# Will this change to a Trainium2 kernel pass its check?

The kernel runs 3 model parts in a row (pythia, gemma, granited) on the 8 cores of one Trainium2 chip. It is written with Tile and Bass and kept as a source tree under src/, which a build step joins into one file. The check builds it, runs it in the instruction-level simulator with the race detector on, and compares the outputs with a reference. The source before the change passes.

## The change

~~~diff
--- a/src/common/exchange.py
+++ b/src/common/exchange.py
@@ -12,6 +12,7 @@
     buffers: dict
     arrivals: int
     counted: bool = False
+    wait: bool = False
     @property
     def slots(self):
         return self.arrivals + (IN_FLIGHT if self.counted else 0)
@@ -21,9 +22,9 @@
         self.sent = []
         self.seen = []
         self.windows = 0
-    def open(self, name, buffers, slots, counted=False):
+    def open(self, name, buffers, slots, counted=False, wait=False):
         self.windows += 1
-        return Window(self, name, buffers, slots, counted)
+        return Window(self, name, buffers, slots, counted, wait)
     def settle(self, left=0):
         while len(self.sent) > left:
             self.wait_sent(0)
@@ -36,13 +37,20 @@
         window.cc.wait_inc(slot, n, acquire_for_writing=[source], block_collective=True)
         window.free_sent.append(slot)
 class Window:
-    def __init__(self, exchange, name, buffers, slots, counted):
+    def __init__(self, exchange, name, buffers, slots, counted, wait):
         self.exchange, self.counted = exchange, counted
         every = [b[:] for b in buffers]
         sems = RING if exchange.windows == 1 else slots
-        with exchange.tc.collective(replica_groups=GROUP, sems=sems, shared_outs=every, stream=name) as cc:
-            cc.wait_entry_barrier(synchronizes=every)
-        self.cc, self.free, self.free_sent = cc, list(cc.sems)[-slots:], []
+        self.block = exchange.tc.collective(replica_groups=GROUP, sems=sems, shared_outs=every, stream=name)
+        self.cc = self.block.__enter__()
+        self.free, self.free_sent = list(self.cc.sems)[-slots:], []
+        if wait:
+            self.cc.wait_entry_barrier(synchronizes=every)
+            self.close()
+    def close(self):
+        if self.block:
+            self.block.__exit__(None, None, None)
+            self.block = None
     def slot(self):
         return self.free.pop(0)
     def sent_slot(self):
@@ -59,6 +67,7 @@
         inc = self.cc.remote_dma_broadcast_einops(
             out, in_, remote_sem=recv, local_sem=sent, sizes=sizes or None, **{form: pattern}
         )
+        self.close()
         self.exchange.seen.append(self.cc.wait_inc(recv, inc, acquire=[out]).ins)
         if self.counted:
             n = self.exchange.nc.gpsimd.remote_dma_broadcast_local_sem_inc
--- a/src/common/program.py
+++ b/src/common/program.py
@@ -48,5 +48,5 @@
         for buffer, (area, shape) in spec.buffers.items():
             self.t[buffer] = self.shelf(area).tile(buffer, shape, BF16, align=DMA_ALIGN)
         tiles = [*(self.t[buffer] for buffer in spec.buffers), *others]
-        setattr(self, name, self.exchange.open(f"{self.owner}_{name}", tiles, spec.slots, spec.counted))
+        setattr(self, name, self.exchange.open(f"{self.owner}_{name}", tiles, spec.slots, spec.counted, spec.wait))
 
--- a/src/gemma/loads.py
+++ b/src/gemma/loads.py
@@ -66,7 +66,7 @@
     yield gains(L)
     for g, tiles in enumerate(GATE_UP):
         for n in range(len(tiles)):
-            yield gate_up(L, g, n, per=(1, 2, 4)[g], pace=(6, 3, 6)[g])
+            yield gate_up(L, g, n, per=(1, 2, 5)[g], pace=3 if (g, n) == (1, 0) else 6)
     for late in range(2):
         for n in range(CORES // 2):
             yield w_down(L, late, n)
--- a/src/gemma/plan.py
+++ b/src/gemma/plan.py
@@ -19,7 +19,8 @@
     "w_gu0a": area(0, 9, "p_outb", "r0c"),
     "w_gu0b": area(9, 9, "p_outb", "r0c"),
     "w_gu0c": area(18, 9, "p_outb", "r0c"),
-    "w_gu1": area(28.5, 27, "p_tail", "r0e"),
+    "w_gu1a": area(28.5, 13.5, "p_tail", "r0e"),
+    "w_gu1b": area(42, 13.5, "p_tail", "r0e"),
     "w_gu2a": area(127.5, 7.5, "p_tail", "r1d"),
     "w_gu2b": area(142.5, 4.5, "p_tail", "r1d"),
     "w_gu2c": area(135, 7.5, "g_attn", "r1d"),
@@ -71,7 +72,7 @@
     "short_beside": banks(3, 1, "g_d0", "r2e"),
 }
 GATE_UP = (
-    ((0, 6, "w_gu0a"), (6, 12, "w_gu0b"), (12, 18, "w_gu0c")), ((0, 18, "w_gu1"),),
+    ((0, 6, "w_gu0a"), (6, 12, "w_gu0b"), (12, 18, "w_gu0c")), ((0, 9, "w_gu1a"), (9, 18, "w_gu1b")),
     ((0, 5, "w_gu2a"), (5, 8, "w_gu2b"), (8, 13, "w_gu2c"), (13, 18, "w_gu2d")),
 )
 SCRATCH = {
@@ -85,7 +86,7 @@
     "pair": Spec({
         "kv_all": ("kv_all", [P, NCH, 2, 2, TC]),
         "x_rows": ("x_rows", [P, NCH, DS]),
-    }, arrivals=2 * NCH, counted=True),
+    }, arrivals=2 * NCH, counted=True, wait=True),
     "rows": Spec({
         "recv_o0": ("recv_o0", [P, CORES, DS]),
         "h2T0": ("h2T0", [P, 1, CORES, DS]),
--- a/src/gemma/stage_attention.py
+++ b/src/gemma/stage_attention.py
@@ -20,11 +20,11 @@
     "load": lambda L: L.loads.some(1),
 }
 STEPS = """
-load rows tq0 qe0 tx10 xe10 tx11 xe11 tx12 xe12 k1 rk0 v1 tk0 ke0 kve1 kvx1 s0 th0 qa1 mm0 ex0 xr0 xr1 xr2 pn0 tp0 pe0 q1 a0 me0
+load load load load rows tq0 qe0 tx10 xe10 tx11 xe11 tx12 xe12 k1 rk0 v1 tk0 ke0 kve1 kvx1 s0 th0 qa1 mm0 ex0 xr0 xr1 xr2 pn0 tp0 pe0 q1 a0 me0
 rs2 rp2 rq1 o00 od00 o01 oc01 o02 od02 o03 oc03 px00 o04 od04 o05 oc05 o06 od06 o07 oc07 px01 add_one_to_gains
 tx20 xe20 tx21 xe21 tx22 xe22 enter_j tx30 xe30 k2 tx31 xe31 v2 kve2 kvx2 sq3 tx32 xe32 xr3 enter_k rk1 tq1 qe1 qa2 tk1 ke1
-q2 rq2 k3 ap0 ya0 yg0 rs3 rp3 v3 kve3 kvx3 ts0 ra0 rb0 s1 th1 x10 yc0 tq2 qe2 qa3 mm1 ex1 tz0 rc0 rd0 q3 rq3 enter_o h0
-th20 he0 hx0 late rk2 tk2 ke2 pn1 tp1 pe1 tq3 qe3 s2 th2 a1 me1 mm2 ex2 o10 od10 o11 oc11 o12 od12 o13 oc13 px10 pn2 tp2 pe2
+q2 rq2 k3 ap0 ya0 yg0 rs3 rp3 v3 kve3 kvx3 ts0 ra0 rb0 s1 th1 x10 yc0 tq2 qe2 qa3 mm1 ex1 rk2 q3 tz0 rc0 rd0 tk2 ke2 pn1 tp1 pe1 h0
+th20 he0 hx0 rq3 enter_o late tq3 qe3 s2 th2 a1 me1 mm2 ex2 o10 od10 o11 oc11 o12 od12 o13 oc13 px10 pn2 tp2 pe2
 o14 od14 o15 oc15 a2 me2 o16 od16 o17 oc17 px11 rk3 tk3 ke3 o20 od20 o21 oc21 o22 od22 o23 oc23 px20
 o24 od24 o25 oc25 o26 od26 o27 oc27 px21 s3 th3 mm3 ex3 pn3
 enter_mid w0 load_third g0 tp3 pe3 u0 gm0 a3 me3 w1 g1 ap1 ya1 yg1 u1 gm1 ts1 ra1 rb1 x11 yc1 o30 od30 o31 oc31 tz1 rc1 rd1
@@ -34,8 +34,10 @@
 """
 LAST = ("ts ra rb x1 yc", "tz rc rd h", "th2 he hx")
 def last_norms(L, n):
-    for name in LAST[n].split():
+    for name in LAST[n].split() if n < 3 else ():
         TABLE[name](L, NCH - 1)
+    if n == 3:
+        L.exchange.settle_key(("x1t", NCH - 1))
 def enter_j(L):
     for c in range(3):
         L.exchange.settle_key(("x_rows", c))
@@ -45,10 +47,10 @@
     L.arena.enter("g_k")
 def enter_o(L):
     L.arena.enter("g_o")
-    L.loads.until("gate_up23")
 def load_third(L):
-    section = L.loads.until("w_down00")
+    section = L.loads.until("gate_up23")
     L.stream.hold_section(section, L.h2_arrived, "leave the DMA engines to the exchanges of the first chunk")
+    L.loads.until("w_down00")
 def enter_mid(L):
     for c in range(NCH):
         L.exchange.settle_key(("kv", c))
--- a/src/granited/plan.py
+++ b/src/granited/plan.py
@@ -47,6 +47,6 @@
         yield name, (f"gathered{n}", shape)
 WINDOWS = {
     "gathers0": Spec(dict(gathered(0, "mix xm hid xa")), 11, counted=True),
-    "gathers1": Spec(dict(gathered(1, "last")), 4, counted=True),
+    "gathers1": Spec(dict(gathered(1, "last")), 4, counted=True, wait=True),
 }
 
--- a/src/granited/stage_decoder.py
+++ b/src/granited/stage_decoder.py
@@ -9,8 +9,8 @@
 from src.granited.residual import Residual, first_x
 LN_EXP, TANH = "natural_log_exp_and_others", "gelu_apprx_tanh_and_others"
 INPUT = (
-    "D00 Z0 D01 X00 g_d1 L2 D02 Z1 D03 X01 g_d2 L3 Z2 rope D04 D05 X02 g_d3 D06 D07 X03 P g_rows L4 keys0 keys1 keys2 keys3 "
-    "r0a L1 U00 S0 U01 G0 N0 F0 P r0s V00 V01 M0 U10 U11 G1 V10 V11 M1 U20 U21 G2 begin first Y0"
+    "D00 Z0 D01 X00 g_d1 L2 D02 Z1 D03 X01 g_d2 L3 Z2 rope D04 D05 X02 g_d3 Z3 D06 D07 X03 g_rows keys0 keys1 keys2 keys3 "
+    "r0a U00 S0 U01 G0 N0 F0 P r0s V00 V01 M0 U10 U11 G1 V10 V11 M1 U20 U21 G2 begin first loads_behind L5 Y0"
 )
 ORDERS = (
     "kv q score r0b open0 L3 soft V20 turn mix r0c L1 tanh V21 M2 U30 U31 G3 V30 input out "
--- a/src/pythia/stage_out.py
+++ b/src/pythia/stage_out.py
@@ -6,7 +6,7 @@
 from src.pythia.config import D, HW, MIX_TILES, NT
 from src.pythia.plan import REGIONS, SPLIT
 SCRIPT = (
-    "m0 s0 m1 s1 r0 g0 gain m2 s2 r1 g1 early m3 half s3 r2 g2 m4 load s4 r3 g3 m5 load s5 r4 g4 m6 s6 r5 g5 m7 s7 m8 s8 m9 s9 tail load load load r6 g6 "
+    "m0 s0 m1 s1 r0 g0 gain m2 s2 r1 g1 early m3 half s3 r2 g2 m4 load s4 r3 g3 m5 load s5 r4 g4 m6 s6 r5 g5 m7 s7 m8 s8 m9 s9 tail load r6 g6 "
     "tx00 tx01 xe00 xe01 sq0 tx02 xe02 rs0 rp0 k0 v0 kve0 kvx0 sq1 exp qa0 q0 sq2 r7 g7 rq0 rs1 rp1 r8 r9 g9"
 )
 def load_residual(L):
~~~

## Review

The diff keeps each collective block open until the first broadcast unless the window has wait=True, and it splits w_gu1 into two tiles. The first question, from the hunk in src/common/exchange.py, is how windows, slots, the entry barrier and the waits are set before the change.

~~~text
$ cat -n src/common/exchange.py | sed -n '1,80p'
1	from typing import NamedTuple
2	import concourse.bass as bass
3	from concourse.libnrt import PhysicalAddress, get_dma_mask_from_physical, logical_to_physical_core_id
4	from src.common.names import CORES, ENG, GROUP
5	from src.common.order import no_dep
6	GATHER = "R p f -> S p R f"
7	SCATTER = "R p S f -> S p R f"
8	RING = 64
9	IN_FLIGHT = 6
10	DMA_ENGINES = 16
11	class Spec(NamedTuple):
12	    buffers: dict
13	    arrivals: int
14	    counted: bool = False
15	    @property
16	    def slots(self):
17	        return self.arrivals + (IN_FLIGHT if self.counted else 0)
18	class Exchange:
19	    def __init__(self, tc):
20	        self.tc, self.nc = tc, tc.nc
21	        self.sent = []
22	        self.seen = []
23	        self.windows = 0
24	    def open(self, name, buffers, slots, counted=False):
25	        self.windows += 1
26	        return Window(self, name, buffers, slots, counted)
27	    def settle(self, left=0):
28	        while len(self.sent) > left:
29	            self.wait_sent(0)
30	    def settle_key(self, key):
31	        for i in reversed(range(len(self.sent))):
32	            if self.sent[i][4] == key:
33	                self.wait_sent(i)
34	    def wait_sent(self, i):
35	        window, slot, n, source, _ = self.sent.pop(i)
36	        window.cc.wait_inc(slot, n, acquire_for_writing=[source], block_collective=True)
37	        window.free_sent.append(slot)
38	class Window:
39	    def __init__(self, exchange, name, buffers, slots, counted):
40	        self.exchange, self.counted = exchange, counted
41	        every = [b[:] for b in buffers]
42	        sems = RING if exchange.windows == 1 else slots
43	        with exchange.tc.collective(replica_groups=GROUP, sems=sems, shared_outs=every, stream=name) as cc:
44	            cc.wait_entry_barrier(synchronizes=every)
45	        self.cc, self.free, self.free_sent = cc, list(cc.sems)[-slots:], []
46	    def slot(self):
47	        return self.free.pop(0)
48	    def sent_slot(self):
49	        if not self.counted:
50	            return None
51	        self.exchange.settle(IN_FLIGHT - 1)
52	        return self.free_sent.pop() if self.free_sent else self.slot()
53	    def gather(self, out, in_, pattern, key=None, **sizes):
54	        self._broadcast("repeat", out, in_, pattern, key, sizes)
55	    def scatter(self, out, in_, pattern, key=None, **sizes):
56	        self._broadcast("rearrange", out, in_, pattern, key, sizes)
57	    def _broadcast(self, form, out, in_, pattern, key, sizes):
58	        sent, recv = self.sent_slot(), self.slot()
59	        inc = self.cc.remote_dma_broadcast_einops(
60	            out, in_, remote_sem=recv, local_sem=sent, sizes=sizes or None, **{form: pattern}
61	        )
62	        self.exchange.seen.append(self.cc.wait_inc(recv, inc, acquire=[out]).ins)
63	        if self.counted:
64	            n = self.exchange.nc.gpsimd.remote_dma_broadcast_local_sem_inc
65	            self.exchange.sent.append((self, sent, n, in_, key))
66	        else:
67	            self.exchange.seen.append(self.cc.last_trigger.ins)
68	    def send(self, moves_of, engines, out, source, arrivals, key=None):
69	        sent, recv = self.sent_slot(), self.slot()
70	        ends = set()
71	        for arm in self.exchange.tc.SwitchCoreId([ENG.Pool], n=128):
72	            rank = arm.logical % CORES
73	            moves = moves_of(rank)
74	            self.cc.remote_dma_fused(transfers_to(arm, moves, recv.sem, engines), local_sem=sent)
75	            ends.add(len(moves) * engines)
76	            if arrivals(rank):
77	                self.cc.wait_inc(recv, arrivals(rank), acquire=[out])
78	        (end,) = ends
79	        self.exchange.sent.append((self, sent, end, source, key))
80	    def to_pair(self, halves, mine, key=None):
~~~

Lines 43-44 wait on the entry barrier inside the block at opening; the change keeps that wait for wait=True windows alone, and send at lines 68-79 does not close. First hazard: buffers of remote cores written before they are free. Which library lines decide what happens when no explicit entry wait is issued?

~~~text
$ grep -rnE 'entry_barrier|def collective|_barrier_waited|synchronizes' lib/concourse
(library or docs, not printed)
~~~

The grep pointed to lib/concourse/tile.py lines 938 to 1416 and 2266: the remote operations appear to take the entry wait once themselves, and the collective definition is at 2266. The question, from the block.__enter__ call in the diff, is what __enter__ does to semaphores.

~~~text
$ cat -n lib/concourse/tile.py | sed -n '2322,2401p'
(library or docs, not printed)
~~~

Those lines hold the docstring of _collective_alloc: it takes slots, starts the barrier and sees to a wait ahead of the block's first operation in each basic block; nesting is said to be unsupported so far, so a second opened window before the first broadcast is a refusal hazard. What do the lines around the alloc enforce on nesting?

~~~text
$ cat -n lib/concourse/tile.py | sed -n '2266,2323p'
(library or docs, not printed)
~~~

From the window(...) hunk in src/common/program.py and the nesting rule just named: where in src are windows opened, and where does each window's gather, scatter or send stand?

~~~text
$ grep -rnE '\.window\(|Spec\(|\.(gather|scatter|send|to_pair)\(|exchange\.open|def window|collective\(|wait_inc\(|\bsems\b' src
src/pythia/plan.py:47:WINDOWS = {"out_window": Spec({"got": ("got", [P, NT, D])}, Columns.arrivals(REGIONS), counted=True)}
src/gemma/plan.py:85:    "pair": Spec({
src/gemma/plan.py:89:    "rows": Spec({
src/gemma/plan.py:93:    "late": Spec({
src/gemma/plan.py:97:    "end0": Spec({"recv0": ("recv0", [P, CORES, DS])}, 5, counted=True),
src/gemma/plan.py:98:    "end1": Spec({f"recv{c}": (f"recv{c}", [P, CORES, DS]) for c in range(1, NCH)}, 12, counted=True),
src/gemma/attention.py:5:def window(c):
src/gemma/stage_down.py:22:    L.layout.scatter(L.end1 if c else L.end0, L.t[f"recv{c}"][:, 2 * n : 2 * n + 2, :], part[:], ("part", number))
src/gemma/stage_down.py:48:        L.layout.gather(L.end0, rows_at(L, c), L.o_mine[:, c, :])
src/gemma/qkv.py:36:    L.pair.to_pair(halves, L.kv_mine[:, c].rearrange("p m f -> p (m f)"), ("kv", c))
src/gemma/oproj.py:23:    L.layout.scatter(L.late if c else L.rows, L.t[f"recv_o{c}"][:, blocks, :], L.part_o[c][:, blocks, :], ("part_o", c))
src/gemma/oproj.py:91:    (L.late if c else L.rows).gather(out, L.x1t[c][:], GATHER, ("x1t", c))
src/common/rows.py:27:        window.scatter(out, parts, "R (S i) b f -> S (R i) b f", key)
src/common/rows.py:33:        window.gather(out, mine, "R (b i) f -> S (R i) b f", b=CORES)
src/common/rows.py:35:        window.send(lambda rank: [
src/common/columns.py:23:            "s": lambda k: self.chunks[k].scatter(),
src/common/columns.py:25:            "g": lambda k: self.chunks[k].region.gather(),
src/common/columns.py:36:        columns.window.gather(self.every.rearrange("p (r c) -> p r c", c=c), self.mine[:, 0:c], GATHER, self.mine_key)
src/common/columns.py:58:        self.region.columns.window.scatter(self.got, src, SCATTER, ("columns_part", self.n))
src/common/exchange.py:11:class Spec(NamedTuple):
src/common/exchange.py:36:        window.cc.wait_inc(slot, n, acquire_for_writing=[source], block_collective=True)
src/common/exchange.py:42:        sems = RING if exchange.windows == 1 else slots
src/common/exchange.py:43:        with exchange.tc.collective(replica_groups=GROUP, sems=sems, shared_outs=every, stream=name) as cc:
src/common/exchange.py:45:        self.cc, self.free, self.free_sent = cc, list(cc.sems)[-slots:], []
src/common/exchange.py:62:        self.exchange.seen.append(self.cc.wait_inc(recv, inc, acquire=[out]).ins)
src/common/exchange.py:77:                self.cc.wait_inc(recv, arrivals(rank), acquire=[out])
src/common/exchange.py:81:        self.send(lambda rank: [
src/common/exchange.py:85:        self.send(lambda rank: [(rank, *part) for part in parts_of(rank)], 1, out, source, lambda rank: parts, key)
src/common/program.py:51:        setattr(self, name, self.exchange.open(f"{self.owner}_{name}", tiles, spec.slots, spec.counted))
src/granited/layer.py:15:        getattr(self, window).gather(self.t[name][:], src, pattern, key, **sizes)
src/granited/layer.py:18:        return self.gather(name, src, key, "R (i m) f -> S (R i) m f", m=CORES)
src/granited/plan.py:49:    "gathers0": Spec(dict(gathered(0, "mix xm hid xa")), 11, counted=True),
src/granited/plan.py:50:    "gathers1": Spec(dict(gathered(1, "last")), 4, counted=True),
src/granited/attend.py:72:    L.mix = L.gather("mix", mt[:].rearrange("p t b -> p (t b)"), "mt")
src/granited/stage_decoder.py:36:    L.x = L.residual.send("xm", out_proj(L, l))[:]
src/granited/stage_decoder.py:38:    L.x = L.residual.send("xa", L.y)[:]
src/granited/stage_decoder.py:73:    L.gather("last", o[:].rearrange("b q t -> b (q t)"), "o")
~~~

Line 2284 of lib/concourse/tile.py asserts that no block is open; the src grep put openings at src/common/program.py line 51, gemma's windows in src/gemma/plan.py, and the x1t gather at src/gemma/oproj.py line 91. From the plan hunks: which areas, scratch tiles and neighbours hold x1t, w_gu1a, w_gu1b and the window buffers, and until which mark?

~~~text
$ cat -n src/gemma/plan.py | sed -n '7,86p'
7	    "w_v": area(102, 4.5, "p_out", "g_k"),
8	    "w_q": area(106.5, 9, "p_out", "g_k"),
9	    "w_o": area(115.5, 9, "p_out", "g_mid"),
10	    "rotary": area(124.5, 2, "p_out", "g_mid"),
11	    "gain_row": area(152.5, 4.5, "p_out", "p_outb"),
12	    "gain_a": area(157, 4.5, "p_out", "g_k"),
13	    "kv_all": area(161.5, 4, "p_out", "g_mid"),
14	    "mask": area(165.5, 0.75, "p_out", "g_o"),
15	    "tables": area(166.25, 3.25, "p_out", "g_d2"),
16	    "x_rows": area(169.5, 2.25, "p_out", "g_d2"),
17	    "sums": area(171.75, 2.75, "p_out", "r2e"),
18	    "xT_first": area(188.5, 4.5, "p_out", "p_tail"),
19	    "w_gu0a": area(0, 9, "p_outb", "r0c"),
20	    "w_gu0b": area(9, 9, "p_outb", "r0c"),
21	    "w_gu0c": area(18, 9, "p_outb", "r0c"),
22	    "w_gu1": area(28.5, 27, "p_tail", "r0e"),
23	    "w_gu2a": area(127.5, 7.5, "p_tail", "r1d"),
24	    "w_gu2b": area(142.5, 4.5, "p_tail", "r1d"),
25	    "w_gu2c": area(135, 7.5, "g_attn", "r1d"),
26	    "w_gu2d": area(58, 7.5, "g_o", "r1d"),
27	    "kv_mine": area(55.5, 2, "p_tail", "g_o"),
28	    "q_work": area(152.5, 4, "p_tail", "g_o"),
29	    "junk": area(147.5, 5, "p_tail", "g_k"),
30	    "xT": area(57.5, 9, "g_attn", "g_k"),
31	    "h2T0": area(66.5, 4.5, "g_attn", "g_last"),
32	    "h2T": area(77.5, 13.5, "g_o", "r1d"),
33	    "qT": area(71, 2, "g_attn", "g_o"),
34	    "kT": area(73, 2, "g_attn", "g_o"),
35	    "a_work": area(174.5, 14, "g_attn", "g_d2"),
36	    "recv_o0": area(193, 4.5, "g_attn", "g_mid"),
37	    "recv_o1": area(95.5, 4.5, "g_o", "g_mid"),
38	    "recv_o2": area(100, 4.5, "g_o", "g_mid"),
39	    "recv_o3": area(91, 4.5, "g_o", "g_late"),
40	    "part_o0": area(188.5, 4.5, "g_attn", "g_late"),
41	    "part_o1": area(106.5, 4.5, "g_o", "g_late"),
42	    "small": area(198.5, 8.25, "g_attn", "r2e"),
43	    "act0": area(147.5, 1, "g_mid", "g_last"),
44	    "act1": area(148.5, 1.5, "g_rows", "r1d"),
45	    "hid0": area(55.5, 2.25, "g_mid", "g_d3"),
46	    "hid1": area(95.5, 6.75, "g_rows", "r2e"),
47	    "w_down00": area(150.5, 10.25, "g_mid", "g_d0"),
48	    "w_down01": area(116, 10.25, "g_late", "g_d1"),
49	    "w_down02": area(95.5, 10.25, "g_late", "g_d2"),
50	    "w_down03": area(105.75, 10.25, "g_last", "g_d3"),
51	    "w_down10": area(36.5, 10.25, "r1a", "r2e"),
52	    "w_down11": area(127.5, 10.25, "r1e", "r2e"),
53	    "w_down12": area(137.75, 10.25, "r1e", "r2e"),
54	    "w_down13": area(77.5, 10.25, "r1e", "r2e"),
55	    "recv0": area(188.5, 4.5, "g_last", "r0a"),
56	    "recv1": area(46.75, 4.5, "r1b", "r2e"),
57	    "recv2": area(51.25, 4.5, "r1b", "r2e"),
58	    "recv3": area(91, 4.5, "r1b", "r2e"),
59	    "part0": area(193, 4.5, "g_d0", "r0a"),
60	    "part1": area(58, 4.5, "r1e", "r2e"),
61	    "o_mine": area(174.5, 2.25, "g_rows", "r2e"),
62	    "work": area(176.75, 3.5, "g_rows", "r2e"),
63	    "rows1": area(161.5, 4.5, "r2a", "r2e"),
64	    "rows2": area(62.5, 4.5, "r2a", "r2e"),
65	    "rows3": area(16, 4.5, "r2a", "r2e"),
66	    "acc": banks(0, 4, "p_out", "g_last"),
67	    "turned": banks(4, 2, "p_out", "g_last"),
68	    "short": banks(6, 2, "p_out", "g_last"),
69	    "acc_beside": banks(0, 2, "g_d0", "r2e"),
70	    "turned_beside": banks(2, 1, "g_d0", "r2e"),
71	    "short_beside": banks(3, 1, "g_d0", "r2e"),
72	}
73	GATE_UP = (
74	    ((0, 6, "w_gu0a"), (6, 12, "w_gu0b"), (12, 18, "w_gu0c")), ((0, 18, "w_gu1"),),
75	    ((0, 5, "w_gu2a"), (5, 8, "w_gu2b"), (8, 13, "w_gu2c"), (13, 18, "w_gu2d")),
76	)
77	SCRATCH = {
78	    "junk": {"junk": 1}, "q_work": {"by_cos": 1, "by_sin": 1, "rotated": 4},
79	    "a_work": {
80	        "s": 2, "prob": 2, "probT": 2, "mix_mine": 2, "yg": 2, "junk_y": 1, "h2": 1, "h2_left": 1, "x1t": 3,
81	        "neg_max": 3, "sums": 3, "inv": 3, "st": 4, "su": 4, "r1": 4, "r2": 4,
82	    },
83	}
84	WINDOWS = {
85	    "pair": Spec({
86	        "kv_all": ("kv_all", [P, NCH, 2, 2, TC]),
~~~

The plan showed that rows holds recv_o0 and h2T0 from g_attn, that w_gu1a and w_gu1b cover the old w_gu1 bytes exactly (28.5+13.5=42, 42+13.5=55.5), and x1t has 3 scratch slots. In the script kvx1 now falls inside the open rows block. Does the switch code near line 2572, found by the earlier lib grep, refuse an open block?

~~~text
$ cat -n lib/concourse/tile.py | sed -n '2530,2609p'
(library or docs, not printed)
~~~

Lines 2559-2573 assert that the body waited for its entry barrier and hold a second refusal, for a switch on the partition id in which a core can skip that wait; those lines held no refusal of a foreign switch. Open hazards: x1t slot reuse, areas left at g_o with moved steps, the load order, granited's input. From the stage_attention hunk: how do the steps and last_norms use these areas?

~~~text
$ cat -n src/gemma/stage_attention.py | sed -n '1,80p'
1	from src.common.names import BF16, P
2	from src.common.order import run_script
3	from src.gemma import attention, oproj, qkv
4	from src.gemma import stage_up as up
5	from src.gemma.config import MJ, NCH, TC
6	from src.gemma.stage_down import open_first
7	from src.gemma.tables import add_one_to_gains, alloc_rows, take_x_rows
8	TABLE = {
9	    "sq": qkv.step_sq, "rs": qkv.step_rs, "rp": qkv.step_rp, "tx": qkv.step_tx, "xe": qkv.step_xe, "k": qkv.step_k,
10	    "v": qkv.step_v, "kve": qkv.step_kve, "kvx": qkv.step_kvx, "rk": qkv.step_rk, "qa": qkv.step_qa,
11	    "q": qkv.step_q, "rq": qkv.step_rq, "tk": qkv.step_tk, "tq": qkv.step_tq, "ke": qkv.step_ke, "qe": qkv.step_qe,
12	    "s": attention.step_s, "th": attention.step_th, "mm": attention.step_mm, "ex": attention.step_ex,
13	    "pn": attention.step_pn, "tp": attention.step_tp, "pe": attention.step_pe, "a": attention.step_a,
14	    "me": attention.step_me, "o": oproj.step_o, "od": oproj.step_od, "oc": oproj.step_oc, "px": oproj.step_px,
15	    "ap": oproj.step_ap, "ya": oproj.step_ya, "yg": oproj.step_yg, "ts": oproj.step_ts, "ra": oproj.step_ra,
16	    "rb": oproj.step_rb, "x1": oproj.step_x1, "yc": oproj.step_yc, "tz": oproj.step_tz, "rc": oproj.step_rc,
17	    "rd": oproj.step_rd, "h": oproj.step_h, "th2": oproj.step_th2, "he": oproj.step_he, "hx": oproj.step_hx,
18	    "w": up.step_w, "u": up.step_u, "g": up.step_g, "gm": up.step_gm,
19	    "add_one_to_gains": add_one_to_gains, "xr": take_x_rows, "rows": lambda L: L.open_window("rows"), "late": lambda L: L.open_window("late"),
20	    "load": lambda L: L.loads.some(1),
21	}
22	STEPS = """
23	load rows tq0 qe0 tx10 xe10 tx11 xe11 tx12 xe12 k1 rk0 v1 tk0 ke0 kve1 kvx1 s0 th0 qa1 mm0 ex0 xr0 xr1 xr2 pn0 tp0 pe0 q1 a0 me0
24	rs2 rp2 rq1 o00 od00 o01 oc01 o02 od02 o03 oc03 px00 o04 od04 o05 oc05 o06 od06 o07 oc07 px01 add_one_to_gains
25	tx20 xe20 tx21 xe21 tx22 xe22 enter_j tx30 xe30 k2 tx31 xe31 v2 kve2 kvx2 sq3 tx32 xe32 xr3 enter_k rk1 tq1 qe1 qa2 tk1 ke1
26	q2 rq2 k3 ap0 ya0 yg0 rs3 rp3 v3 kve3 kvx3 ts0 ra0 rb0 s1 th1 x10 yc0 tq2 qe2 qa3 mm1 ex1 tz0 rc0 rd0 q3 rq3 enter_o h0
27	th20 he0 hx0 late rk2 tk2 ke2 pn1 tp1 pe1 tq3 qe3 s2 th2 a1 me1 mm2 ex2 o10 od10 o11 oc11 o12 od12 o13 oc13 px10 pn2 tp2 pe2
28	o14 od14 o15 oc15 a2 me2 o16 od16 o17 oc17 px11 rk3 tk3 ke3 o20 od20 o21 oc21 o22 od22 o23 oc23 px20
29	o24 od24 o25 oc25 o26 od26 o27 oc27 px21 s3 th3 mm3 ex3 pn3
30	enter_mid w0 load_third g0 tp3 pe3 u0 gm0 a3 me3 w1 g1 ap1 ya1 yg1 u1 gm1 ts1 ra1 rb1 x11 yc1 o30 od30 o31 oc31 tz1 rc1 rd1
31	h1 o32 od32 o33 oc33 px30 th21 he1 hx1 o34 od34 o35 oc35 o36 od36 o37 oc37 px31 w2 g2 u2 gm2 w3 g3 ap2 ya2 yg2 enter_late
32	u3 gm3 ts2 ra2 rb2 x12 w4 g4 yc2 tz2 rc2 rd2 h2 u4 gm4 th22 he2 hx2 w5 g5 u5 gm5 early w6 g6 u6 gm6 w7 g7 u7 gm7
33	w8 g8 u8 gm8 ap3 enter_last ya3 yg3 open_end
34	"""
35	LAST = ("ts ra rb x1 yc", "tz rc rd h", "th2 he hx")
36	def last_norms(L, n):
37	    for name in LAST[n].split():
38	        TABLE[name](L, NCH - 1)
39	def enter_j(L):
40	    for c in range(3):
41	        L.exchange.settle_key(("x_rows", c))
42	    L.arena.enter("g_j")
43	def enter_k(L):
44	    L.exchange.settle_key(("x_rows", 3))
45	    L.arena.enter("g_k")
46	def enter_o(L):
47	    L.arena.enter("g_o")
48	    L.loads.until("gate_up23")
49	def load_third(L):
50	    section = L.loads.until("w_down00")
51	    L.stream.hold_section(section, L.h2_arrived, "leave the DMA engines to the exchanges of the first chunk")
52	def enter_mid(L):
53	    for c in range(NCH):
54	        L.exchange.settle_key(("kv", c))
55	    L.arena.enter("g_mid")
56	    L.hid = {0: L.place("hid0", [P, MJ, 1, TC], BF16)}
57	def enter_late(L):
58	    L.arena.enter("g_late")
59	    for key in ("w_down01", "w_down02"):
60	        L.loads.until(key)
61	def enter_last(L):
62	    for c in (2, 3):
63	        L.exchange.settle_key(("part_o", c))
64	    L.arena.enter("g_last")
65	    L.loads.until("w_down03")
66	TABLE.update({
67	    "warm": lambda L, n: L.consts.warm_up(L.acc([P, 512]), n), "enter_j": enter_j, "enter_k": enter_k, "enter_o": enter_o, "enter_mid": enter_mid, "load_third": load_third, "enter_late": enter_late,
68	    "enter_last": enter_last,
69	})
70	def first_steps(L, y0):
71	    L.x = y0
72	    step = lambda do: lambda *numbers: do(L, *numbers)
73	    steps = {name: step(TABLE[name]) for name in "tx xe sq rs rp k v kve kvx qa q rq".split()}
74	    return {**steps, "exp": lambda: L.nc.scalar.preload_act_table_set("exp_and_others")}
75	def run(L, others):
76	    alloc_rows(L)
77	    L.qT = L.place("qT", [P, 2, NCH, TC], BF16)
78	    L.kT = L.place("kT", [P, 2, NCH, TC], BF16)
79	    run_script(STEPS, {**TABLE, **others, "open_end": open_first}, L, nc=L.nc)
~~~

The x1t gather was printed at src/gemma/oproj.py line 91 and the diff settles the key ("x1t", NCH - 1) in last_norms for n == 3. The question is which tiles the steps tz, rc, rd, h and hx allocate, write and send, and whether the settled send is issued before that settle.

~~~text
$ cat -n src/gemma/oproj.py | sed -n '14,93p'
14	        L.exchange.settle_key(("part_o", c - 2))
15	        L.part_o[c] = L.place(f"part_o{c % 2}", [P, CORES, DS], BF16)
16	    return L.part_o[c]
17	def step_od(L, c, b):
18	    L.nc.vector.tensor_copy(o_part(L, c)[:, b, :], L.ps_y[c, b][:])
19	def step_oc(L, c, b):
20	    L.nc.scalar.copy(o_part(L, c)[:, b, :], L.ps_y[c, b][:])
21	def step_px(L, c, half):
22	    blocks = slice(4 * half, 4 * half + 4)
23	    L.layout.scatter(L.late if c else L.rows, L.t[f"recv_o{c}"][:, blocks, :], L.part_o[c][:, blocks, :], ("part_o", c))
24	def row_sum(L, sums):
25	    total = L.turned([P, 1], F32)
26	    L.layout.row_sums(total, sums)
27	    return total
28	def row_mean(L, r, total):
29	    mean_plus_eps(L.nc, r[:], total[:], D, EPS)
30	def power(L, r):
31	    inverse_root_pool(L.nc, r[:], r[:], L.consts.columns[-0.5][:])
32	def step_ap(L, c):
33	    L.ps_sum[c] = L.short([P, DS])
34	    L.layout.add_parts(L.ps_sum[c], L.t[f"recv_o{c}"])
35	def step_ya(L, c):
36	    L.st_mine[0, c] = L.scratch("st", [P, 1], F32)
37	    junk = L.scratch("junk_y", [P, DS], BF16)
38	    square_sum(L.nc, junk[:], L.ps_sum[c][:], L.st_mine[0, c][:])
39	def step_yg(L, c):
40	    L.yg[c] = L.scratch("yg", [P, DS], F32)
41	    L.nc.vector.tensor_tensor(L.yg[c][:], L.ps_sum[c][:], L.gains[:, 0, :], ALU.mult)
42	def step_ts(L, c):
43	    L.total[0, c] = row_sum(L, L.st_mine[0, c])
44	def step_ra(L, c):
45	    L.r1[c] = L.scratch("r1", [P, 1], F32)
46	    row_mean(L, L.r1[c], L.total[0, c])
47	def step_rb(L, c):
48	    power(L, L.r1[c])
49	def step_x1(L, c):
50	    L.nc.vector.scalar_tensor_tensor(
51	        L.x1[:, c, :], L.yg[c][:], L.r1[c][:], L.x_rows[:, c, :], ALU.mult, ALU.add
52	    )
53	def step_yc(L, c):
54	    L.st_mine[1, c] = L.scratch("su", [P, 1], F32)
55	    junk = L.scratch("junk_y", [P, DS], BF16)
56	    square_sum(L.nc, junk[:], L.x1[:, c, :], L.st_mine[1, c][:])
57	def step_tz(L, c):
58	    L.total[1, c] = row_sum(L, L.st_mine[1, c])
59	def step_rc(L, c):
60	    L.r2[c] = L.scratch("r2", [P, 1], F32)
61	    row_mean(L, L.r2[c], L.total[1, c])
62	def step_rd(L, c):
63	    power(L, L.r2[c])
64	def step_h(L, c):
65	    L.h2[c] = L.scratch("h2", [P, DS], BF16)
66	    L.nc.vector.scalar_tensor_tensor(
67	        L.h2[c][:], L.x1[:, c, :], L.r2[c][:], L.gains[:, 1, :], ALU.mult, ALU.mult
68	    )
69	    L.h2_left[c] = L.scratch("h2_left", [P, 2, CORES, ROWS], BF16)
70	    left = L.h2[c][:, 2 * P :].rearrange("p (m o f) -> p m o f", m=2, o=1)
71	    own = L.layout.own_block[:].rearrange("p (m b f) -> p m b f", m=1, f=1)
72	    shape = [P, 2, CORES, ROWS]
73	    L.nc.vector.tensor_tensor(
74	        L.h2_left[c][:], left.to_broadcast(shape), own.to_broadcast(shape), ALU.mult
75	    )
76	def step_th2(L, c):
77	    tp = L.ps_h[c] = L.turned([P, 2, P])
78	    transposes(L.nc, [(tp[:, j, :], L.h2[c][:, j * P : (j + 1) * P]) for j in range(2)], L.ident[:])
79	    left = L.ps_left[c] = L.short([P, 2, ROWS])
80	    for m in range(2):
81	        product(L.nc, left[:, m, :], L.h2_left[c][:, m].rearrange("p b f -> p (b f)"), L.layout.row_of[:])
82	def step_he(L, c):
83	    L.exchange.settle_key(("x1t", c - 3))
84	    L.x1t[c] = L.scratch("x1t", [P, DS], BF16)
85	    L.nc.scalar.copy(L.x1t[c][:, : 2 * P], L.ps_h[c][:].rearrange("p j t -> p (j t)"))
86	    L.x1t_ready[c] = L.nc.scalar.copy(
87	        L.x1t[c][:, 2 * P :], L.ps_left[c][:].rearrange("p m i -> p (m i)")
88	    )
89	def step_hx(L, c):
90	    out = L.h2T[:, c - 1] if c else L.h2T0[:, 0]
91	    (L.late if c else L.rows).gather(out, L.x1t[c][:], GATHER, ("x1t", c))
92	def h2_tile(L, k, late):
93	    b, j = divmod(k, 2)
~~~

Besides gemma, the diff gives granited gathers1 wait=True and adds Z3, loads_behind and L5 to INPUT while dropping L4, L1 and one P. The question is what these tokens issue, where gathers0 and gathers1 are opened relative to the first gather, and which area each load needs.

~~~text
$ cat -n src/granited/stage_decoder.py | sed -n '1,80p'
1	from src.common.handover import Output
2	from src.common.names import BF16
3	from src.common.order import behind, run_script, see_all
4	from src.common.pe import copy_in_turn, transposes
5	from src.granited.attend import mix, scores, softmax, turn
6	from src.granited.config import B, LAYERS
7	from src.granited.mlp import down_proj, gate_up, gather_hid, out_proj
8	from src.granited.project import alloc_keys, prep_keys, project_kv, project_q
9	from src.granited.residual import Residual, first_x
10	LN_EXP, TANH = "natural_log_exp_and_others", "gelu_apprx_tanh_and_others"
11	INPUT = (
12	    "D00 Z0 D01 X00 g_d1 L2 D02 Z1 D03 X01 g_d2 L3 Z2 rope D04 D05 X02 g_d3 D06 D07 X03 P g_rows L4 keys0 keys1 keys2 keys3 "
13	    "r0a L1 U00 S0 U01 G0 N0 F0 P r0s V00 V01 M0 U10 U11 G1 V10 V11 M1 U20 U21 G2 begin first Y0"
14	)
15	ORDERS = (
16	    "kv q score r0b open0 L3 soft V20 turn mix r0c L1 tanh V21 M2 U30 U31 G3 V30 input out "
17	    "r0d L8 V31 M3 U40 U41 G4 V40 V41 M4 gate_up silu r0e L6 U50 U51 G5 V50 V51 M5 U60 U61 G6 down send ahead "
18	    "next0 next1 next2 next3 V60 V61 M6",
19	    "r1a L6 W1 kv q score r1b L2 O soft U70 turn mix r1c L2 tanh U71 G7 V70 V71 M7 out r1d L2 U80 U81 G8 V80 V81 M8 "
20	    "gate_up silu r1e W1 L4 D10 D11 X10 D20 D21 X20 D30 D31 X30 down send ahead next0 next1 next2 next3",
21	    "r2a open1 W1 L2 kv q score r2b W1 L3 soft D12 turn mix tanh D13 X11 D22 D23 X21 D32 D33 X31 r2c L2 out "
22	    "D14 D15 X12 D24 D25 X22 D34 D35 X32 r2d gate_up silu D16 D17 X13 D26 D27 X23 D36 D37 X33 S1 N1 F1 "
23	    "r2e down last S2 N2 F2 S3 N3 F3 stores_behind Y1 Y2 Y3",
24	)
25	def begin(L, y):
26	    L.nc.scalar.preload_act_table_set(LN_EXP)
27	    L.tables.take_x(y)
28	    L.residual = Residual(L)
29	def wait_behind(L, engine, inst):
30	    behind(L.tc, engine.nop().ins, inst.ins, "leave the DMA engines to the gather")
31	def open_window(L, n, before):
32	    L.open_window(f"gathers{n}", *(before.place() if n else ()))
33	    if n:
34	        before.use(L.gathers1)
35	def out(L, l):
36	    L.x = L.residual.send("xm", out_proj(L, l))[:]
37	def send(L, l):
38	    L.x = L.residual.send("xa", L.y)[:]
39	def ahead(L):
40	    alloc_keys(L)
41	    L.nc.scalar.preload_act_table_set(LN_EXP)
42	def run(L, before):
43	    for l, order in enumerate((INPUT + " " + ORDERS[0], *ORDERS[1:])):
44	        names = [f"r{l}{part}" for part in "abcde"] + "g_d1 g_d2 g_d3 g_rows r0s".split()
45	        stages = {name: (lambda stage: lambda: L.arena.enter(stage))(name) for name in names}
46	        run_script(order, {
47	            **stages, **before.words(), "L": lambda n: L.w.some(n),
48	            "loads_behind": lambda: wait_behind(L, L.nc.sync, L.arrived),
49	            "exchange_behind": lambda: wait_behind(L, L.nc.gpsimd, L.arrived),
50	            "stores_behind": lambda: wait_behind(L, L.nc.sync, L.nc.gpsimd.nop()),
51	            "begin": lambda: begin(L, before.y), "open": lambda n: open_window(L, n, before),
52	            "w": lambda *digits: L.consts.warm_up(L.bank("warming"), int("".join(map(str, digits)))),
53	            "keys": lambda n: (n or alloc_keys(L), prep_keys(L, l, n)), "next": lambda n: prep_keys(L, l + 1, n),
54	            "rope": lambda: L.tables.rope(L.psum()), "first": lambda: first_x(L),
55	            "kv": lambda: project_kv(L, l), "q": lambda: project_q(L, l), "score": lambda: scores(L, l),
56	            "soft": lambda: softmax(L, l), "turn": lambda: turn(L, l), "mix": lambda: mix(L, l),
57	            "tanh": lambda: L.nc.scalar.preload_act_table_set(TANH), "input": lambda: L.residual.load(L.tables.x_own),
58	            "out": lambda: out(L, l), "gate_up": lambda: gate_up(L, l), "silu": lambda: gather_hid(L, l),
59	            "ahead": lambda: ahead(L), "down": lambda: down_proj(L, l), "send": lambda: send(L, l),
60	            "last": lambda: last(L, L.residual.last(L.y)),
61	        }, nc=L.nc)
62	    see_all(L.tc, L.nc.sync, [*L.stream.seen, *L.exchange.seen])
63	    y = Output(L, [L.t["last"]])
64	    y.store(slice(None), y.tiles[0][:].rearrange("b r n -> b (r n)"), by_all=True, queue=L.nc.scalar)
65	    L.exchange.settle()
66	def last(L, res):
67	    nc = L.nc
68	    o = L.small("osb", [B, 128, 2], BF16)
69	    for t in range(2):
70	        ps = L.ring("products", [B, 128], BF16)
71	        transposes(nc, [(ps[:], res[:, 32 * t : 32 * t + 32])], L.ident[:])
72	        copy_in_turn(nc, t + 1)(o[:, :, t], ps[:])
73	    L.gather("last", o[:].rearrange("b q t -> b (q t)"), "o")
~~~

Lines 12-13 hold P and L4 around g_rows; L is defined at line 47, and P comes with before.words(); loads_behind waits on L.arrived. With IN_FLIGHT 6 the sends x1t1, x1t2 and x1t3 likely remain open at g_d3. From the stage_down gathers printed by the earlier grep: what do the words P, Z, D, X, N and F issue and settle?

~~~text
$ cat -n src/gemma/stage_down.py | sed -n '1,80p'
1	from src.common.handover import Output
2	from src.common.names import ALU, BF16, CORES, F32, P
3	from src.common.norms import square_sum
4	from src.common.pe import accumulate, copy_in_turn
5	from src.gemma.config import DS, MJ, NCH, TC
6	from src.gemma.oproj import power, row_mean, row_sum
7	from src.gemma.stage_up import late_words
8	PARTS = 4
9	def project_down(L, c, b):
10	    nc = L.nc
11	    if b % 2 == 0:
12	        L.pieces += 1
13	        L.exchange.settle_key(("part", L.pieces - PARTS))
14	        L.part[c, b // 2] = L.pieces, L.place(f"part{min(c, 1)}", [P, 2, DS], BF16, bufs=PARTS)
15	    ps = L.acc([P, DS])
16	    columns = slice(b % 2 * DS, (b % 2 + 1) * DS)
17	    late, n = min(c, 1), max(c - 1, 0)
18	    accumulate(nc, ps[:], [(L.hid[late][:, k, n, :], L.w_down[late, b // 2][:, k, columns]) for k in range(MJ)])
19	    copy_in_turn(nc, b)(L.part[c, b // 2][1][:, b % 2, :], ps[:])
20	def exchange_piece(L, c, n):
21	    number, part = L.part[c, n]
22	    L.layout.scatter(L.end1 if c else L.end0, L.t[f"recv{c}"][:, 2 * n : 2 * n + 2, :], part[:], ("part", number))
23	def sum_rows(L, c):
24	    nc = L.nc
25	    L.ps_y2[c] = L.short([P, DS])
26	    L.layout.add_parts(L.ps_y2[c], L.t[f"recv{c}"])
27	    if c == 0:
28	        L.o_mine = L.place("o_mine", [P, NCH, DS], BF16)
29	    L.st_mine[2, c] = L.shelf("work").tile("ss2", [P, 1], F32, bufs=2)
30	    squares = L.shelf("work").tile("squares", [P, DS], BF16, bufs=2)
31	    square_sum(nc, squares[:], L.ps_y2[c][:], L.st_mine[2, c][:])
32	    L.y2[c] = L.shelf("work").tile("y2", [P, DS], F32, bufs=2)
33	    nc.vector.tensor_tensor(L.y2[c][:], L.ps_y2[c][:], L.gains[:, 2, :], ALU.mult)
34	def row_norm(L, c):
35	    total = row_sum(L, L.st_mine[2, c])
36	    r3 = L.shelf("work").tile("r3", [P, 1], F32, bufs=2)
37	    row_mean(L, r3, total)
38	    power(L, r3)
39	    L.nc.vector.scalar_tensor_tensor(
40	        L.o_mine[:, c, :], L.y2[c][:], r3[:], L.x1[:, c, :], ALU.mult, ALU.add
41	    )
42	def rows_at(L, c):
43	    return L.t[f"rows{c}"] if c else L.y.tiles[0]
44	def finish(L, c):
45	    if c:
46	        L.layout.send_to_root(L.end_rows, rows_at(L, c)[:], L.o_mine[:, c, :])
47	    else:
48	        L.layout.gather(L.end0, rows_at(L, c), L.o_mine[:, c, :])
49	def store(L, c):
50	    tile = rows_at(L, c)
51	    Output(L, [tile]).store(slice(c * TC, (c + 1) * TC), tile[:].rearrange("t b f -> t (b f)"))
52	def open_first(L):
53	    L.y = Output.place(L, ["y1"], [P, CORES, DS])
54	    L.open_window("end0", *L.y.tiles)
55	def begin(L):
56	    L.beside, L.pieces = "_beside", 0
57	def settle_parts(L):
58	    L.exchange.settle()
59	class Beside:
60	    def __init__(self, L, last_norms):
61	        self.L, self.last_norms = L, last_norms
62	    @property
63	    def y(self):
64	        return self.L.y
65	    def words(self):
66	        step = lambda do: lambda *numbers: do(self.L, *numbers)
67	        return {
68	            "D": step(project_down), "X": step(exchange_piece), "S": step(sum_rows), "N": step(row_norm),
69	            "F": step(finish), "Y": step(store), "P": step(settle_parts), "O": step(lambda L: L.open_window("end1")),
70	            "W": step(lambda L, n: L.loads.some(n)), "Z": step(self.last_norms), **late_words(step),
71	        }
72	    def place(self):
73	        return [self.L.tile(f"rows{c}", [P, CORES, DS], BF16, f"rows{c}") for c in range(1, NCH)]
74	    def use(self, window):
75	        self.L.end_rows = window
~~~

Lines 57-58 make P a full settle, so dropping P before g_rows leaves x1t1 and x1t2 open past keys0, while Z3 settles x1t3. X00 follows the opening of end0, O opens end1 and open0 opens gathers0, with no second opening printed before the first broadcast of each. Which granited tiles, opened at g_d3, g_rows or r0a, lie on 174.5 to 188.5, where a_work held x1t until g_d2?

~~~text
$ cat -n src/granited/plan.py | sed -n '1,52p'
1	from src.common.arena import area, banks
2	from src.common.exchange import Spec
3	from src.common.names import CORES, P
4	from src.granited.config import B
5	AREAS = {
6	    "gathered0": area(166.25, 5, "r0b", "r2e"),
7	    "gathered1": area(102.5, 4, "r2a", "r2e"),
8	    "table32": area(76.25, 0.75, "g_mid", "r2e"),
9	    "consts": area(71, 5.25, "g_mid", "r2e"),
10	    "kt": area(180.25, 8.25, "g_d3", "r2a"),
11	    "small": area(188.5, 8.5, "r0s", "r2e"),
12	    "products": banks(4, 4, "g_d0", "r2e"),
13	    "keys": banks(4, 4, "g_d0", "r2e"),
14	    "warming": banks(0, 1, "r1a", "r2e"),
15	}
16	PAGES = {
17	    "g_d1": {0: "k0 150.5 k1 154.5"},
18	    "g_d2": {0: "kv 118.5 q0 122.5 q1 66.5"},
19	    "g_rows": {0: "v0 102.5 v1 106.5 o0 110.5 o1 114.5"},
20	    "r0a": {0: "gu0 150.5"},
21	    "r0b": {0: "gu1 118.5 d0 161.5 d1 66.5"},
22	    "r0c": {0: "gu2 102.5"},
23	    "r0d": {0: "gu3 0 d2 8 d3 12", 1: "k0 16 k1 20 kv 24 q0 110.5 q1 114.5"},
24	    "r0e": {1: "v0 150.5 v1 154.5 o0 118.5 o1 122.5 gu0 102.5 gu1 0"},
25	    "r1a": {1: "gu2 8 gu3 16 d0 161.5 d1 66.5 d2 28.5 d3 32.5"},
26	    "r1b": {2: "k0 110.5 k1 114.5"},
27	    "r1c": {2: "kv 150.5 q0 154.5"},
28	    "r1d": {2: "q1 118.5 v0 122.5"},
29	    "r1e": {2: "v1 24 o0 0 o1 4 gu0 8"},
30	    "r2a": {2: "gu1 110.5 gu2 28.5"},
31	    "r2b": {2: "gu3 150.5 d0 106.5 d1 118.5"},
32	    "r2c": {2: "d2 122.5 d3 24"},
33	}
34	LAST_USE = {"kv": "a", "q": "a", "v": "b", "o": "c", "gu": "d", "d": "e"}
35	def pages(stage):
36	    for l, words in PAGES[stage].items():
37	        words = words.split()
38	        yield from ((l, key, float(at)) for key, at in zip(words[::2], words[1::2]))
39	for stage in PAGES:
40	    for l, key, at in pages(stage):
41	        tag = key.rstrip("0123456789")
42	        last = (f"r{l - 1}e" if l else "g_rows") if tag == "k" else f"r{l}{LAST_USE[tag]}"
43	        AREAS[f"{key}_{l}"] = area(at, 8 if tag == "gu" else 4, stage, last)
44	def gathered(n, names):
45	    for name in names.split():
46	        shape = [B, CORES, 256] if name == "last" else [P, CORES, 4 * B if name == "hid" else 2 * B]
47	        yield name, (f"gathered{n}", shape)
48	WINDOWS = {
49	    "gathers0": Spec(dict(gathered(0, "mix xm hid xa")), 11, counted=True),
50	    "gathers1": Spec(dict(gathered(1, "last")), 4, counted=True),
51	}
~~~

Line 10 of src/granited/plan.py puts kt on 180.25 to 188.5 from g_d3, inside a_work's 174.5 to 188.5. O_mine and work cover 174.5 to 180.25, so one of them or kt likely meets each x1t slot before P. The exact scratch offsets were not read, and neither were alloc_keys, late_words and loads.py. What does the check report for the sends left open?

## Verdict

1. The change keeps collective blocks open until a first broadcast, splits w_gu1, reorders loads and steps, and drops P before g_rows. 2. Blocks: lib/concourse/tile.py 2284 refuses nesting. In the printed scripts rows reaches px00, late px10, end0 X00, end1 X10 and gathers0 mix without another opening between; Pythia's openings were not read. 3. w_gu1a and w_gu1b cover 28.5 to 55.5, as before; q3 and rq3 stay ahead of enter_o. 4. Loads: L2, L3 and L5 cover the five k, kv, q and five v, o, gu0 pages; the source of L.arrived and the Gemma load counts were not read, so they stay open. 5. Main risk: P settles everything (stage_down.py 57-58). Exchange lines 51 and 9 keep at most six sends. After enter_last the list is x1t1 and x1t2; X00, X01, hx3 and X02 bring it to six; Z3 removes x1t3, and X03 fits without popping. 6. Before, P ran a full settle ahead of keys0. Now keys0, likely allocating kt, comes first, over a_work at 180.25 to 188.5, while the waits for x1t1 and x1t2 come only at F0 and the later P. N0's power, by its name on Pool, and S0 precede F0. 7. Likely kt's slot waits for x1t tiles whose release waits behind it: deadlock. A data race is the lesser alternative.

Forecast: deadlock.

## The check

~~~text
tile_stack_pythia_gemma_granited.py: 50 modules, 2517 lines
E   concourse.bass_interp.DeadlockException: Deadlock detected!
E   Tile granited_kt_0_6114 (needed by I-6124, InstTensorCopy from src/granited/project.py:22) is waiting for a slot of tag 'granited_kt_0' (without tag= or offset=, a tile's tag is its name) of pool 'arena' (bufs=1); live tiles on the bytes of that tag's free slots: gemma_a_work_11936_5425, gemma_a_work_11936_5664.
E   Tile granited_keys_0_6157 (needed by I-6158, InstMatmult from src/common/pe.py:21) is waiting for a slot of tag 'granited_keys_0' (without tag= or offset=, a tile's tag is its name) of pool 'banks' (bufs=4); all of that tag's slots are held by granited_keys_0_6115, granited_keys_0_6125, granited_keys_0_6136, granited_keys_0_6146.
E   If the tiles on a line above must be live at the same time, raise bufs= for their tag or give some of them another tag.
E   If tiles on the same bytes must be live at the same time, give one of them other bytes, for example with offset= or a larger ring window.
Core 0 deadlocked waiting for tile slot granited_kt_0_6114 (space=SB, bytes=1081344, tag=Some("granited_kt_0_arena_95")) in I-6124
Core 0 deadlocked waiting for tile slot granited_kt_0_6114 (space=SB, bytes=1081344, tag=Some("granited_kt_0_arena_95")) in I-6134
Core 0 deadlocked waiting for tile slot granited_keys_0_6157 (space=PSUM, bytes=262144, tag=Some("granited_keys_0_banks_98")) in I-6158
(cores stuck: [0]; every core's waits and its program are in check.log)
1 failed
~~~

## Finding the cause

The check stopped at the build: kt waits for a slot while tiles gemma_a_work_11936_5425 and gemma_a_work_11936_5664 are live on its bytes. From those names: does check.log tell what the engines are waiting for?

~~~text
$ grep -rnE 'a_work_11936|granited_kt_0_6114' check.log
21664:Core 0 deadlocked waiting for tile slot granited_kt_0_6114 (space=SB, bytes=1081344, tag=Some("granited_kt_0_arena_95")) in instruction I-6124
21665:Core 0 deadlocked waiting for tile slot granited_kt_0_6114 (space=SB, bytes=1081344, tag=Some("granited_kt_0_arena_95")) in instruction I-6134
24615:E   Tile granited_kt_0_6114 (needed by I-6124, InstTensorCopy from src/granited/project.py:22) is waiting for a slot of tag 'granited_kt_0' (without tag= or offset=, a tile's tag is its name) of pool 'arena' (bufs=1); live tiles on the bytes of that tag's free slots: gemma_a_work_11936_5425, gemma_a_work_11936_56
~~~

The message names the tag a_work_11936 with two live tiles. From L.scratch in src/gemma/oproj.py line 84 and SCRATCH in src/gemma/plan.py lines 77-83: where are scratch offsets laid out, and which calls settle x1t sends in the changed tree?

~~~text
$ grep -rnE 'SCRATCH|def scratch|settle_key\(|exchange\.settle\(|"x1t"|def alloc_keys|"kt"' src
src/gemma/layer.py:6:from src.gemma.plan import SCRATCH, WINDOWS
src/gemma/layer.py:17:    def scratch(self, tag, shape, dtype):
src/gemma/layer.py:18:        ((area, bufs),) = ((area, tags[tag]) for area, tags in SCRATCH.items() if tag in tags)
src/gemma/plan.py:78:SCRATCH = {
src/gemma/plan.py:81:        "s": 2, "prob": 2, "probT": 2, "mix_mine": 2, "yg": 2, "junk_y": 1, "h2": 1, "h2_left": 1, "x1t": 3,
src/gemma/stage_attention.py:40:        L.exchange.settle_key(("x1t", NCH - 1))
src/gemma/stage_attention.py:43:        L.exchange.settle_key(("x_rows", c))
src/gemma/stage_attention.py:46:    L.exchange.settle_key(("x_rows", 3))
src/gemma/stage_attention.py:56:        L.exchange.settle_key(("kv", c))
src/gemma/stage_attention.py:65:        L.exchange.settle_key(("part_o", c))
src/gemma/stage_down.py:13:        L.exchange.settle_key(("part", L.pieces - PARTS))
src/gemma/stage_down.py:58:    L.exchange.settle()
src/gemma/oproj.py:14:        L.exchange.settle_key(("part_o", c - 2))
src/gemma/oproj.py:83:    L.exchange.settle_key(("x1t", c - 3))
src/gemma/oproj.py:84:    L.x1t[c] = L.scratch("x1t", [P, DS], BF16)
src/gemma/oproj.py:91:    (L.late if c else L.rows).gather(out, L.x1t[c][:], GATHER, ("x1t", c))
src/common/columns.py:53:        columns.L.exchange.settle_key(("columns_part", self.n - 3))
src/common/columns.py:70:            L.exchange.settle_key(("columns_mine", self.n % 3))
src/common/exchange.py:31:    def settle_key(self, key):
src/common/exchange.py:59:        self.exchange.settle(IN_FLIGHT - 1)
src/granited/layer.py:20:        self.exchange.settle_key(tag)
src/granited/project.py:7:def alloc_keys(L):
src/granited/project.py:8:    L.kt = L.place("kt", [128, 16, KTW], BF16)
src/granited/plan.py:10:    "kt": area(180.25, 8.25, "g_d3", "r2a"),
src/granited/stage_decoder.py:65:    L.exchange.settle()
~~~

Line 8 of src/granited/project.py places the whole kt, and settle_key with x1t stands at stage_attention.py line 40 and oproj.py line 83, beside two full settles. Log lines 21664-21665 show I-6124 and I-6134 waiting for the slot of kt. Do the lines of L.scratch show that the tag a_work_11936 is x1t?

~~~text
$ cat -n src/gemma/layer.py | sed -n '1,50p'
1	from src.common.names import BF16, F32, P
2	from src.common.program import Layer
3	from src.common.rows import RowLayout
4	from src.gemma.config import NCH, TC
5	from src.gemma.loads import all_loads
6	from src.gemma.plan import SCRATCH, WINDOWS
7	from src.gemma.tables import build_mask
8	class Gemma(Layer):
9	    def __init__(self, program):
10	        super().__init__(program, "gemma", WINDOWS)
11	        self.rotary, self.beside = [], ""
12	        for name in (
13	            "xT ps_x ps_kv ps_q rotated ps_rot ps_s s neg_max sums prob ps_p probT ps_o mix_mine ps_y "
14	            "part_o ps_sum yg st_mine total r1 r2 h2 h2_left ps_h ps_left x1t x1t_ready ps_u act w_gu w_down part ps_y2 y2"
15	        ).split():
16	            setattr(self, name, {})
17	    def scratch(self, tag, shape, dtype):
18	        ((area, bufs),) = ((area, tags[tag]) for area, tags in SCRATCH.items() if tag in tags)
19	        return self.shelf(area).tile(tag, shape, dtype, bufs)
20	    def acc(self, shape):
21	        return self.ring("acc" + self.beside, shape, F32)
22	    def turned(self, shape, dtype=BF16):
23	        return self.ring("turned" + self.beside, shape, dtype)
24	    def short(self, shape):
25	        return self.ring("short" + self.beside, shape, F32)
26	    def load_early(self):
27	        self.loads = self.stream.follow("gemma", all_loads(self))
28	        self.loads.until("gains")
29	    def build_early(self):
30	        self.open_window("pair")
31	        build_mask(self)
32	        for name in ("ss_x", "r_x"):
33	            self.t[name] = self.shelf("tables").tile(name, [P, NCH], F32)
34	        self.layout = RowLayout(self.nc, self.shelf("sums"), self.shelf("tables"), self.ident)
35	    def place_tail(self):
36	        self.tile("kv_mine", [P, NCH, 2, TC], BF16, "kv_mine")
~~~

The two live tiles carry the numbers 5425 and 5664, likely taken from the instruction counter. Do the log's instructions with these numbers, or those around F0 and P, show a wait that names a source?

~~~text
$ grep -rnE 'I-(5425|5426|5427|5428|5664|5665|5666|5667|5668): |timed_kernel/(hx|he|P|F0|Z3)\b.*|layer=timed_kernel/(N0|S0)' check.log
(nothing)
~~~

L.scratch goes to self.shelf(area).tile(tag, shape, dtype, bufs), and the search for instruction numbers and layers in check.log was empty. From that call: which lines turn a scratch tag into the name with the offset 11936?

~~~text
$ grep -rnE 'class Shelf|def shelf|def tile|offset|bufs' src/common
src/common/arena.py:47:        self._sb = self.tc.tile_pool(name="arena", bufs=1)
src/common/arena.py:48:        self._ps = self.tc.tile_pool(name="banks", bufs=1, space=bass.MemoryType.PSUM)
src/common/arena.py:57:    def tile(self, owner, name, shape, dtype, at, bufs):
src/common/arena.py:61:        assert at + bufs * slot <= a.size, f"{owner}'s area {name} is too small"
src/common/arena.py:64:        return pool.tile(list(shape), dtype, name=place, tag=place, bufs=bufs, offset=a.start + at)
src/common/arena.py:68:    def place(self, area, shape, dtype, at=0, bufs=1):
src/common/arena.py:70:        return self.arena.tile(self.owner, area, shape, dtype, at, bufs)
src/common/arena.py:75:    def shelf(self, area):
src/common/arena.py:79:class Shelf:
src/common/arena.py:83:    def tile(self, name, shape, dtype, bufs=1, align=32):
src/common/arena.py:87:            self.names[name], self.end = (at, room, bufs), at + room * bufs
src/common/arena.py:89:        assert size_of(shape, dtype) <= room and bufs == count, f"{name} had {room} bytes, {count} times"
src/common/arena.py:90:        return self.places.place(self.area, shape, dtype, at, bufs)
src/common/program.py:41:    def tile(self, name, shape, dtype, area=None, at=0):
src/common/program.py:44:    def small(self, name, shape, dtype, bufs=1, align=32):
src/common/program.py:45:        return self.shelf("small").tile(name, shape, dtype, bufs, align)
~~~

Shelf.tile at src/common/arena.py lines 83-90 passes a tag's position to places.place, and lines 57-64 place it, so 11936 is likely x1t's position in a_work. Log lines 21664-21665 show I-6124 and I-6134 waiting for kt; the printed log lines do not name x1t. Does settling the three x1t sends at Z3 free kt's bytes before keys0?

The message names granited_kt_0_6114, which waits for bytes under two live tiles of gemma_a_work_11936, likely x1t1 and x1t2. Line 8 of src/granited/project.py places kt, on the bytes from 180.25 to 188.5 of src/granited/plan.py line 10. At Z3, exchange.sent likely still holds the gathers of x1t1 and x1t2 from oproj.py line 91, since the limit of IN_FLIGHT, 6, is not exceeded. The old P, exchange.settle at stage_down.py line 58, stood before g_rows and emptied the list ahead of keys0. The change dropped that P, kept the later one after F0, and added Z3 after g_d3, where line 40 of stage_attention.py settles x1t3 alone. The waits that release x1t1 and x1t2 then come after the kt copies that need their bytes, and the scheduler stops.

~~~diff
--- a/src/gemma/stage_attention.py
+++ b/src/gemma/stage_attention.py
@@ -37,7 +37,8 @@
     for name in LAST[n].split() if n < 3 else ():
         TABLE[name](L, NCH - 1)
     if n == 3:
-        L.exchange.settle_key(("x1t", NCH - 1))
+        for c in range(1, NCH):
+            L.exchange.settle_key(("x1t", c))
 def enter_j(L):
     for c in range(3):
         L.exchange.settle_key(("x_rows", c))
~~~

The waits for the sends of x1t1, x1t2 and x1t3 come ahead of keys0, so kt should get its slot and the build likely completes. P keeps its later place, and the part sends stay open until then. The run then likely passes.

~~~text
tile_stack_pythia_gemma_granited.py: 50 modules, 2518 lines
Relative error of output 0 in the simulator: 3.907e-03
Relative error of output 1 in the simulator: 6.517e-03
Relative error of output 2 in the simulator: 7.707e-03
1 passed
~~~

## Why

The build stopped in Tile's scheduler: granited_kt_0_6114 waited for bytes on which two tiles of gemma_a_work_11936 were live. In src/granited/plan.py kt lies at 180.25 to 188.5, within a_work's 174.5 to 188.5 in src/gemma/plan.py. The old INPUT in src/granited/stage_decoder.py ran P, a full exchange.settle, before keys0. The change kept only the P after keys0, and its Z3 settled x1t3 alone, so the sends of x1t1 and x1t2 were likely still unsettled at keys0. With Z3 settling those two as well, the check passed. No printed log line names x1t, and the patch added both settles together, so the runs do not separate them.

In these runs kt got its slot where the sends of x1t1, x1t2 and x1t3 were settled before keys0, and did not where Z3 settled x1t3 alone.

Read before the verdict: src/common/exchange.py:1-80, lib/concourse/tile.py:2322-2401, lib/concourse/tile.py:2266-2323, src/gemma/plan.py:7-86, lib/concourse/tile.py:2530-2609, src/gemma/stage_attention.py:1-80, src/gemma/oproj.py:14-93, src/granited/stage_decoder.py:1-80, src/gemma/stage_down.py:1-80, src/granited/plan.py:1-52.
